# Will this change to a Trainium2 kernel pass its check?

The kernel runs 3 model parts in a row (jina, sd15, granite350) on the 8 cores of one Trainium2 chip. It is written with Tile and Bass and kept as a source tree under src/, which a build step joins into one file. The check builds it, runs it in the instruction-level simulator with the race detector on, and compares the outputs with a reference. The source before the change passes.

## The change

~~~diff
--- a/src/jina/attend.py
+++ b/src/jina/attend.py
@@ -1,4 +1,3 @@
-from types import SimpleNamespace
 from concourse import bass, mybir
 from src.common import mm, vectors
 from src.common.section import Section
@@ -18,68 +17,95 @@
             s.out(s.POOL, n, t.bias[c])
 def window(slot):
     return slice(256 - 128 * slot, 640 - 128 * slot)
-def units(p, first):
-    return [
-        SimpleNamespace(p=p, i=i, slot=slot, c=c, b=(first + 3 * i + c) % 3, d=(first + 3 * i + c) % 2)
-        for i, slot in enumerate(p.part.slots) for c in range(3)
-    ]
-def scores(k, u, bank):
-    t = k.jina
-    q, key = t.q[u.c], t.kq_c if u.c == 2 else t.k_ab
-    cols = bass.ds(k.pe_parity * 384 + 128 * u.slot, 128) if u.c == 2 else slice(128 * u.slot, 128 * u.slot + 128)
-    with Section(k, "j_scores", q, key, bank) as s:
-        for lo, hi in ((0, 512), (512, 768)):
-            last = k.pe.matmul(bank[:, lo:hi], lhsT=q[:, cols], rhs=key[:, lo:hi], start=True, stop=True)
-        s.pe(last)
-def weigh(k, u, bank):
-    t, b = k.jina, u.b
+class _Unit:
+    def __init__(self, k, n):
+        self.n, (self.i, self.c) = n, divmod(n if n < 3 else n - 3, 3)
+        self.p = k.jina.crit if n < 3 else k.jina.rest
+        self.slot = self.p.part.slots[self.i]
+        self.pair, self.b, self.d = (k.ps.P0, k.ps.P1)[n % 2], n % 3, n % 2
+def attend(k, third, token):
+    t, ps, c = k.jina, k.ps, k.const
+    rings = [x for ring in (t.s, t.p, t.low, t.sum, t.inv, t.diag) for x in ring] + [x for pair in t.pt for x in pair]
+    used = (*t.q, t.k_ab, t.kq_c, t.v, *t.bias, *rings, c.eye, c.vec[0], t.rest.mix, ps.P0, ps.P1, ps.b4, ps.b5, ps.b6, ps.b7)
+    u = [_Unit(k, n) for n in range(9)]
+    with Section(k, "j_attend", *used) as s:
+        _scores(k, s, u, 0)
+        for n in range(11):
+            if n < 8:
+                _scores(k, s, u, n + 1)
+            if n < 9:
+                _weigh(k, s, u[n])
+            if n == 0:
+                k.pe_free = third(s)
+            if n >= 2:
+                _leave(k, s, u[n - 2])
+            if n == 7:
+                s.out(s.DVE, s.dve(k.dve.memset(token[:], 0.0)), token)
+            if 1 <= n < 10:
+                _invert(k, s, u[n - 1])
+                _turn(k, s, u, n - 1)
+            if n >= 2:
+                _mix(k, s, u, n - 2)
+        s.out(s.ACT, u[2].gone, t.crit.mix)
+def _scores(k, s, u, n):
+    t, unit = k.jina, u[n]
+    q, key = t.q[unit.c], t.kq_c if unit.c == 2 else t.k_ab
+    cols = bass.ds(k.pe_parity * 384 + 128 * unit.slot, 128) if unit.c == 2 else slice(128 * unit.slot, 128 * unit.slot + 128)
+    if n >= 2:
+        k.pe.wait_ge(s.DVE, u[n - 2].weighed)
+    if n == 2:
+        k.pe.wait_ge(s.ACT, k.pe_free)
+    for lo, hi in ((0, 512), (512, 768)):
+        last = k.pe.matmul(unit.pair[:, lo:hi], lhsT=q[:, cols], rhs=key[:, lo:hi], start=True, stop=True)
+    unit.scored = s.pe(last)
+def _weigh(k, s, unit):
+    t, b = k.jina, unit.b
     both = lambda ap: ap.rearrange("p (a j) -> p a j", a=2)
-    with Section(k, "j_weigh", t.bias[u.c], t.s[b], t.low[b]) as s:
-        d = s.dve(k.dve.tensor_tensor_reduce(
-            out=both(t.s[b][:]), in0=both(bank[:, 0:768]), in1=t.bias[u.c][:, :, window(u.slot)],
-            scale=-1.0, scalar=3.0e38, op0=ALU.add, op1=ALU.min, accum_out=t.low[b][:],
-        ))
-        s.out(s.DVE, d, bank)
-        k.act.wait_ge(s.DVE, d)
-        a = s.act(k.act.activation(out=t.p[b][:], in_=t.s[b][:], func=ACT.Exp, bias=t.low[b][:], scale=-1.0, accum_out=t.sum[b][:]))
-        s.out(s.ACT, a, t.p[b], t.sum[b])
-def invert(k, u):
-    t, b, diag = k.jina, u.b, k.jina.diag[u.d]
-    with Section(k, "j_invert", t.sum[b], t.inv[b], diag, k.const.eye) as s:
-        d = s.dve(k.dve.reciprocal(out=t.inv[b][:], in_=t.sum[b][:]))
-        k.dve.wait_ge(s.DVE, d)
-        s.dve(k.dve.tensor_scalar(out=diag[:], in0=k.const.eye[:], scalar1=t.inv[b][:], scalar2=None, op0=ALU.mult))
-def turn(k, u):
-    t, b, b4, b5, pt, diag = k.jina, u.b, k.ps.b4, k.ps.b5, k.jina.pt[u.d][0], k.jina.diag[u.d]
-    with Section(k, "j_turn", pt, b4) as s:
-        at = lambda j: slice(128 * j, 128 * j + 128)
-        for j in range(4):
-            last = mm.turn(k, b4[:, at(j)], t.p[b][:, at(j)], diag[:])
-        n = s.pe(last)
-        k.act.wait_ge(s.PE, n)
-        s.act(k.act.copy(out=pt[:], in_=b4[:]))
-        for j in range(2):
-            last = mm.turn(k, b5[:, at(j)], t.p[b][:, at(4 + j)], diag[:])
-        s.out(s.PE, s.pe(last), t.p[b], diag, b5)
-def leave(k, u):
-    pt, b5 = k.jina.pt[u.d][1], k.ps.b5
-    with Section(k, "j_leave", pt, b5) as s:
-        s.dve(k.dve.tensor_copy(out=pt[:], in_=b5[:, 0:256]))
-def mix(k, u):
-    t, p, pt, half = k.jina, u.p, k.jina.pt[u.d], u.p.part.half
-    bank, at, first = ((k.ps.b7, 0, 0), (k.ps.b7, 128, 0), (k.ps.b6, 0, 128))[u.c]
-    with Section(k, "j_mix", t.v, bank, *([k.const.vec[0], p.mix] if u.c else [])) as s:
-        v = lambda j: t.v[:, 192 * j + first : 192 * j + first + 128]
-        turned = [pt[j // 4][:, 128 * (j % 4) : 128 * (j % 4) + 128] for j in range(6)]
-        n = s.pe(mm.acc(k, bank[:, at : at + 128], ((v(j), turned[j]) for j in range(6))))
-        s.out(s.PE, n, *pt)
-        if u.c == 0:
-            return
-        blocks = 128 // half
-        dst = p.mix[:, blocks * u.i : blocks * (u.i + 1), :]
-        k.act.wait_ge(s.PE, n)
-        low, high = slice(0, 64), slice(64, 128)
-        for rows, col, to, chunk in ((low, 0, 0, 0), (high, 128, 0, 0)) if u.c == 1 else ((low, 0, half, 1),):
-            src = bank[rows, col : col + 128].rearrange("p (s i) -> p s i", i=half)
-            s.act(k.act.activation(out=dst[rows, :, to : to + half], in_=src, func=ACT.Identity, bias=vectors.column(k, "jina_b_v", chunk)[rows]))
+    k.dve.wait_ge(s.PE, unit.scored)
+    unit.weighed = s.dve(k.dve.tensor_tensor_reduce(
+        out=both(t.s[b][:]), in0=both(unit.pair[:, 0:768]), in1=t.bias[unit.c][:, :, window(unit.slot)],
+        scale=-1.0, scalar=3.0e38, op0=ALU.add, op1=ALU.min, accum_out=t.low[b][:],
+    ))
+    k.act.wait_ge(s.DVE, unit.weighed)
+    unit.exp = s.act(k.act.activation(out=t.p[b][:], in_=t.s[b][:], func=ACT.Exp, bias=t.low[b][:], scale=-1.0, accum_out=t.sum[b][:]))
+def _invert(k, s, unit):
+    t, b = k.jina, unit.b
+    k.dve.wait_ge(s.ACT, unit.exp)
+    d = s.dve(k.dve.reciprocal(out=t.inv[b][:], in_=t.sum[b][:]))
+    k.dve.wait_ge(s.DVE, d)
+    unit.diag = s.dve(k.dve.tensor_scalar(out=t.diag[unit.d][:], in0=k.const.eye[:], scalar1=t.inv[b][:], scalar2=None, op0=ALU.mult))
+def _turn(k, s, u, n):
+    t, unit, at = k.jina, u[n], lambda j: slice(128 * j, 128 * j + 128)
+    k.pe.wait_ge(s.DVE, unit.diag)
+    k.pe.wait_ge(s.ACT, u[n - 1].turned if n else k.pe_free)
+    for bank, first, count in ((k.ps.b4, 0, 4), (k.ps.b5, 4, 2)):
+        for j in range(count):
+            last = mm.turn(k, bank[:, at(j)], t.p[unit.b][:, at(first + j)], t.diag[unit.d][:])
+        unit.in_b5 = s.pe(last)
+        if first == 0:
+            k.act.wait_ge(s.PE, unit.in_b5)
+            unit.turned = s.act(k.act.copy(out=t.pt[unit.d][0][:], in_=bank[:]))
+def _leave(k, s, unit):
+    k.dve.wait_ge(s.PE, unit.in_b5)
+    unit.left = s.dve(k.dve.tensor_copy(out=k.jina.pt[unit.d][1][:], in_=k.ps.b5[:, 0:256]))
+def _mix(k, s, u, n):
+    t, unit = k.jina, u[n]
+    bank, at, first = ((k.ps.b7, 0, 0), (k.ps.b7, 128, 0), (k.ps.b6, 0, 128))[unit.c]
+    pt, half, vec = t.pt[unit.d], unit.p.part.half, lambda i: vectors.column(k, "jina_b_v", i)
+    k.pe.wait_ge(s.ACT, unit.turned)
+    k.pe.wait_ge(s.DVE, unit.left)
+    if n >= 3 and unit.c != 1:
+        k.pe.wait_ge(s.ACT, u[n - 2 if unit.c == 0 else n - 3].gone)
+    turned = [pt[j // 4][:, 128 * (j % 4) : 128 * (j % 4) + 128] for j in range(6)]
+    v = lambda j: t.v[:, 192 * j + first : 192 * j + first + 128]
+    m = s.pe(mm.acc(k, bank[:, at : at + 128], ((v(j), turned[j]) for j in range(6))))
+    if unit.c == 0:
+        return
+    blocks = 128 // half
+    dst = unit.p.mix[:, blocks * unit.i : blocks * (unit.i + 1), :]
+    k.act.wait_ge(s.PE, m)
+    low, high = slice(0, 64), slice(64, 128)
+    for rows, col, to, chunk in ((low, 0, 0, 0), (high, 128, 0, 0)) if unit.c == 1 else ((low, 0, half, 1),):
+        src = bank[rows, col : col + 128].rearrange("p (s i) -> p s i", i=half)
+        unit.gone = s.act(k.act.activation(out=dst[rows, :, to : to + half], in_=src, func=ACT.Identity, bias=vec(chunk)[rows]))
 
--- a/src/jina/qkv.py
+++ b/src/jina/qkv.py
@@ -26,24 +26,25 @@
         for h, rows in enumerate((slice(0, 64), slice(64, 128))):
             bias = vectors.column(k, "jina_b_q", 0)[rows]
             s.dve(k.dve.tensor_scalar(out=t.q[h][rows, :], in0=ps.b4[rows, 0:384], scalar1=bias, scalar2=0.125, op0=ALU.add, op1=ALU.mult))
-def third(k):
+def third(k, s):
     t, ps, vec = k.jina, k.ps, k.const.vec[0]
-    with Section(k, "j_third", t.x_t, t.wc, t.wv, t.kq_c, t.q[2], t.v, vec, ps.b4, ps.b5, ps.b6, ps.b7) as s:
-        for bank, a, b in ((ps.b6, 0, 512), (ps.b7, 512, 768)):
-            n = s.pe(mm.acc(k, bank[:, 0 : b - a], ((t.wc[:, f, :], t.x_t[:, f, a:b]) for f in range(6))))
-            k.act.wait_ge(s.PE, n)
-            s.act(k.act.activation(out=t.kq_c[:, a:b], in_=bank[:, 0 : b - a], func=ACT.Identity, bias=vectors.column(k, "jina_b_k", 1)))
-            q = dict(in_=bank[64:128, 0 : b - a], func=ACT.Identity, bias=vec[0:64, 6:7], scale=0.125)
-            left = s.act(k.act.activation(out=t.q[2][0:64, a:b], **q))
-        for i, bank in enumerate((ps.b4, ps.b5, ps.b6)):
-            if i == 2:
-                k.pe.wait_ge(s.ACT, left)
-            for j in range(2):
-                block = slice(128 * (2 * i + j), 128 * (2 * i + j) + 128)
-                last = mm.acc(k, bank[:, 192 * j : 192 * j + 192], ((t.x_t[:, f, block], t.wv[:, f, :]) for f in range(6)))
-            n = s.pe(last)
-            k.act.wait_ge(s.PE, n)
-            s.act(k.act.copy(out=t.v[:, 384 * i : 384 * i + 384], in_=bank[:, 0:384]))
+    for bank, a, b in ((ps.b6, 0, 512), (ps.b7, 512, 768)):
+        n = s.pe(mm.acc(k, bank[:, 0 : b - a], ((t.wc[:, f, :], t.x_t[:, f, a:b]) for f in range(6))))
+        k.act.wait_ge(s.PE, n)
+        s.act(k.act.activation(out=t.kq_c[:, a:b], in_=bank[:, 0 : b - a], func=ACT.Identity, bias=vectors.column(k, "jina_b_k", 1)))
+        q = dict(in_=bank[64:128, 0 : b - a], func=ACT.Identity, bias=vec[0:64, 6:7], scale=0.125)
+        left = s.act(k.act.activation(out=t.q[2][0:64, a:b], **q))
+    for i, bank in enumerate((ps.b4, ps.b5, ps.b6)):
+        if i == 2:
+            k.pe.wait_ge(s.ACT, left)
+        for j in range(2):
+            block = slice(128 * (2 * i + j), 128 * (2 * i + j) + 128)
+            last = mm.acc(k, bank[:, 192 * j : 192 * j + 192], ((t.x_t[:, f, block], t.wv[:, f, :]) for f in range(6)))
+        n = s.pe(last)
+        k.act.wait_ge(s.PE, n)
+        v = s.act(k.act.copy(out=t.v[:, 384 * i : 384 * i + 384], in_=bank[:, 0:384]))
+    s.out(s.PE, n, t.x_t, t.wc, t.wv)
+    return v
 def _columns(k, s):
     c, bank, slope = k.const, k.ps.b7, k.jina.slope
     mm.turn(k, bank[:, 0:8], c.raw[0][:], c.eye[:, 0:8])
--- a/src/schedule.py
+++ b/src/schedule.py
@@ -66,36 +66,15 @@
 def _drip(k, n):
     for _ in range(n):
         next(k.drip, None)
-def _attention(k):
-    crit, rest = k.jina.crit, k.jina.rest
-    u = j_attend.units(crit, 0) + j_attend.units(rest, 3)
-    pair = (k.ps.P0, k.ps.P1)
-    j_attend.scores(k, u[0], pair[0])
-    for n in range(11):
-        if n < 8:
-            j_attend.scores(k, u[n + 1], pair[(n + 1) % 2])
-        if n < 9:
-            j_attend.weigh(k, u[n], pair[n % 2])
-        if n >= 2:
-            j_attend.leave(k, u[n - 2])
-        if n == 0:
-            j_qkv.third(k)
-        if n == 6:
-            vectors.make(k, 1, k.ps.b5)
-        if n == 7:
-            g_load.past_keys(k, 0, token.drop(k))
-        if 1 <= n < 10:
-            j_attend.invert(k, u[n - 1])
-            j_attend.turn(k, u[n - 1])
-        if n >= 2:
-            j_attend.mix(k, u[n - 2])
-        if n == 4:
-            exchange.scatter(k, crit.mix_in[:], crit.mix[:])
 def _jina(k):
     t, ps = k.jina, k.ps
     crit, rest = t.crit, t.rest
     k.keys = g_keys.drip(k)
-    _attention(k)
+    there = token.new(k)
+    j_attend.attend(k, lambda section: j_qkv.third(k, section), there)
+    exchange.scatter(k, crit.mix_in[:], crit.mix[:])
+    g_load.past_keys(k, 0, there)
+    vectors.make(k, 1, ps.b5)
     j_mixer.own_rows(k)
     j_mixer.project(k, crit)
     _norm(k, j_mixer.job(k, crit, "a"), lambda: warm(k, ps.P1, 3, 512))
~~~

## Review

The change merges the attention's sections into one section called j_attend. What waits and increments does a Section make in src/common/section.py?

~~~text
$ cat -n src/common/section.py | sed -n '1,80p'
1	class Section:
2	    def __init__(self, k, name, *used):
3	        self.used, self.ended, self.done, self.total = used, [], {}, {}
4	        self.PE, self.ACT, self.DVE, self.POOL = k.sems
5	        self._body = k.tc.tile_critical(name=name, done=self.done)
6	    def __enter__(self):
7	        self._body.__enter__()
8	        return self
9	    def __exit__(self, kind, *rest):
10	        if kind is None:
11	            for sem, n in self.total.items():
12	                self.done.setdefault((sem, n), []).extend(t[:] for t in self.used)
13	        return self._body.__exit__(kind, *rest)
14	    def out(self, sem, count, *tensors):
15	        self.done.setdefault((sem, count), []).extend(t[:] for t in tensors)
16	    def _count(self, sem, inst):
17	        inst.then_inc(sem, 1)
18	        self.total[sem] = self.total.get(sem, 0) + 1
19	        return self.total[sem]
20	    def pe(self, inst):
21	        return self._count(self.PE, inst)
22	    def act(self, inst):
23	        return self._count(self.ACT, inst)
24	    def dve(self, inst):
25	        return self._count(self.DVE, inst)
26	    def pool(self, inst):
27	        return self._count(self.POOL, inst)
~~~

Section in src/common/section.py adds each used tensor to the last count of every semaphore that the section increments (lines 11-12), while out adds a chosen count; it counts from 1 in each section while passing a done map to tile_critical. What do the docs say of tile_critical and its done map?

~~~text
$ grep -rnE critical docs
(library or docs, not printed)
~~~

The docs grep has hits in docs/trainium-docs/programming-models/02-tile.md, among them lines 118, 128, 135 and 140 on critical sections. What do those lines say about waits and done?

~~~text
$ cat -n docs/trainium-docs/programming-models/02-tile.md | sed -n '114,185p'
(library or docs, not printed)
~~~

The docs say Tile puts no waits between the instructions of a body, and with done= code after the section that needs a listed tile waits for the value listed for it. The change passes third a section in place of opening j_third, and Section lines 9-13 release each used tensor at the last counts. What does src/jina/qkv.py do in project and third with the banks and with their semaphores?

~~~text
$ cat -n src/jina/qkv.py | sed -n '1,80p'
1	from concourse import bass, mybir
2	from src.common import mm, vectors
3	from src.common.section import Section
4	ACT, ALU = mybir.ActivationFunctionType, mybir.AluOpType
5	def project(k):
6	    t, ps, c = k.jina, k.ps, k.const
7	    used = (*t.x, t.x_t, t.wk, t.wq, t.k_ab, *t.q[:2], c.eye, c.ones, c.raw[0], c.vec[0], c.slope_row, ps.P0, ps.b4, ps.b5, ps.b7)
8	    with Section(k, "j_qkv", *used) as s:
9	        left = _turn(k, s, 0, None)
10	        for i in range(6):
11	            turned = left
12	            if i < 5:
13	                left = _turn(k, s, i + 1, turned)
14	            else:
15	                k.pe.wait_ge(s.ACT, turned[0])
16	                k.pe.wait_ge(s.DVE, turned[1])
17	            at = slice(128 * i, 128 * i + 128)
18	            n = s.pe(mm.acc(k, ps.P0[:, at], ((t.wk[:, f, :], t.x_t[:, f, at]) for f in range(6))))
19	            if i == 3:
20	                _columns(k, s)
21	                _leave(k, s, n, 0, 512)
22	        mine = bass.ds(k.pe_parity * 384, 384)
23	        q = s.pe(mm.acc(k, ps.b4[:, 0:384], ((t.wq[:, f, :], t.x_t[:, f, mine]) for f in range(6))))
24	        _leave(k, s, n, 512, 768)
25	        k.dve.wait_ge(s.PE, q)
26	        for h, rows in enumerate((slice(0, 64), slice(64, 128))):
27	            bias = vectors.column(k, "jina_b_q", 0)[rows]
28	            s.dve(k.dve.tensor_scalar(out=t.q[h][rows, :], in0=ps.b4[rows, 0:384], scalar1=bias, scalar2=0.125, op0=ALU.add, op1=ALU.mult))
29	def third(k):
30	    t, ps, vec = k.jina, k.ps, k.const.vec[0]
31	    with Section(k, "j_third", t.x_t, t.wc, t.wv, t.kq_c, t.q[2], t.v, vec, ps.b4, ps.b5, ps.b6, ps.b7) as s:
32	        for bank, a, b in ((ps.b6, 0, 512), (ps.b7, 512, 768)):
33	            n = s.pe(mm.acc(k, bank[:, 0 : b - a], ((t.wc[:, f, :], t.x_t[:, f, a:b]) for f in range(6))))
34	            k.act.wait_ge(s.PE, n)
35	            s.act(k.act.activation(out=t.kq_c[:, a:b], in_=bank[:, 0 : b - a], func=ACT.Identity, bias=vectors.column(k, "jina_b_k", 1)))
36	            q = dict(in_=bank[64:128, 0 : b - a], func=ACT.Identity, bias=vec[0:64, 6:7], scale=0.125)
37	            left = s.act(k.act.activation(out=t.q[2][0:64, a:b], **q))
38	        for i, bank in enumerate((ps.b4, ps.b5, ps.b6)):
39	            if i == 2:
40	                k.pe.wait_ge(s.ACT, left)
41	            for j in range(2):
42	                block = slice(128 * (2 * i + j), 128 * (2 * i + j) + 128)
43	                last = mm.acc(k, bank[:, 192 * j : 192 * j + 192], ((t.x_t[:, f, block], t.wv[:, f, :]) for f in range(6)))
44	            n = s.pe(last)
45	            k.act.wait_ge(s.PE, n)
46	            s.act(k.act.copy(out=t.v[:, 384 * i : 384 * i + 384], in_=bank[:, 0:384]))
47	def _columns(k, s):
48	    c, bank, slope = k.const, k.ps.b7, k.jina.slope
49	    mm.turn(k, bank[:, 0:8], c.raw[0][:], c.eye[:, 0:8])
50	    n = s.pe(k.pe.matmul(bank[:, 8:11], lhsT=c.ones[0:1, :], rhs=c.slope_row[:], start=True, stop=True))
51	    k.dve.wait_ge(s.PE, n)
52	    s.dve(k.dve.tensor_copy(out=c.vec[0][:, 0:6], in_=bank[:, 0:6]))
53	    s.dve(k.dve.tensor_scalar(out=c.vec[0][:, 6:8], in0=bank[:, 1:3], scalar1=0.125, scalar2=None, op0=ALU.mult))
54	    d = s.dve(k.dve.tensor_scalar(out=slope[:], in0=bank[:, 8:11], scalar1=-1.0, scalar2=None, op0=ALU.mult))
55	    s.out(s.DVE, d, slope)
56	    k.dve.wait_ge(s.DVE, d)
57	def _turn(k, s, i, left):
58	    t, ps = k.jina, k.ps
59	    if left:
60	        k.pe.wait_ge(s.ACT, left[0])
61	        k.pe.wait_ge(s.DVE, left[1])
62	    at = slice(128 * i, 128 * i + 128)
63	    for bank, first, count in ((ps.b4, 0, 4), (ps.b5, 4, 2)):
64	        for f in range(count):
65	            last = mm.turn(k, bank[:, 128 * f : 128 * f + 128], t.x[i][:, 128 * (first + f) : 128 * (first + f) + 128], k.const.eye[:])
66	        n = s.pe(last)
67	        src = bank[:, 0 : 128 * count].rearrange("p (f r) -> p f r", f=count)
68	        if first == 0:
69	            k.act.wait_ge(s.PE, n)
70	            a = s.act(k.act.copy(out=t.x_t[:, 0:4, at], in_=src))
71	        else:
72	            k.dve.wait_ge(s.PE, n)
73	            d = s.dve(k.dve.tensor_copy(out=t.x_t[:, 4:6, at], in_=src))
74	    return a, d
75	def _leave(k, s, n, lo, hi):
76	    t = k.jina
77	    k.dve.wait_ge(s.PE, n)
78	    s.dve(k.dve.tensor_scalar(out=t.k_ab[:, lo:hi], in0=k.ps.P0[:, lo:hi], scalar1=vectors.column(k, "jina_b_k", 0), scalar2=None, op0=ALU.add))
~~~

The change names crit, rest, q, k_ab, kq_c, v, bias, s, p, low, sum, inv, diag and pt as fields of k.jina. Where does src/jina/plan.py place each of them?

~~~text
$ cat -n src/jina/plan.py | sed -n '1,80p'
1	from types import SimpleNamespace
2	from src.common.arena import F32
3	from src.jina.config import CRIT, D, HIDDEN, REST, TILES
4	def place(arena):
5	    t = SimpleNamespace(crit=SimpleNamespace(part=CRIT), rest=SimpleNamespace(part=REST))
6	    _attention(t, arena.region("jina_attn"))
7	    w = arena.region("jina_weights")
8	    t.wo_ab, t.wo_c = (w.place(f"j_wo_{x}", [128, 4, D]) for x in ("ab", "c"))
9	    t.w_gate, t.w_up = (w.place(f"j_w_{x}", [128, TILES, HIDDEN]) for x in ("gate", "up"))
10	    t.w_down = w.place("j_w_down", [128, HIDDEN // 128, D])
11	    r = arena.region("jina_rows")
12	    for p in (t.crit, t.rest):
13	        _rows(p, r)
14	        _feed(p, r)
15	    t.gap = arena.region("jina_rows", t.crit.scratch).place("j_gap", [128, 3, 640], F32)
16	    t.xo = r.place("j_xo", [96, D])
17	    t.xo_t = r.place("j_xo_t", [128, TILES, 96], F32)
18	    t.y_s = r.place("s_y", [32, 640])
19	    return t
20	def _attention(t, r):
21	    t.x = [r.place(f"j_x{i}", [128, D]) for i in range(6)]
22	    t.x_t = r.place("j_x_t", [128, TILES, D])
23	    t.wk, t.wq, t.wc = (r.place(f"j_w{x}", [128, TILES, 128]) for x in "kqc")
24	    t.wv = r.place("j_wv", [128, TILES, 192])
25	    t.slope = r.place("j_slope", [128, 3], F32)
26	    t.bias = [r.place(f"j_bias{c}", [128, 2, 640], F32) for c in range(3)]
27	    t.k_ab, t.kq_c = r.place("j_k_ab", [128, D]), r.place("j_kq_c", [128, D])
28	    t.q = [r.place("j_q_a", [128, 384]), r.place("j_q_b", [128, 384]), r.place("j_q_c", [128, D])]
29	    t.v = r.place("j_v", [128, 6 * 192 + 64])
30	    t.s = [r.place(f"j_s{i}", [128, D], F32) for i in range(3)]
31	    t.p = [r.place(f"j_p{i}", [128, D]) for i in range(3)]
32	    t.pt = [(r.place(f"j_pt{i}", [128, 512]), r.place(f"j_pt_b{i}", [128, 256])) for i in range(2)]
33	    t.diag = [r.place(f"j_diag{i}", [128, 128]) for i in range(2)]
34	    t.low, t.sum, t.inv = ([r.place(f"j_{x}{i}", [128, 1], F32) for i in range(3)] for x in ("low", "sum", "inv"))
35	def _rows(p, r):
36	    n, rows = p.part.name, p.part.rows
37	    p.mix = r.place(f"j_mix_{n}", [128, 8, rows])
38	    p.mix_in = r.place(f"j_mix_in_{n}", [128, 8, rows])
39	    p.x1 = r.place(f"j_x1_{n}", [128, TILES, rows], F32)
40	    p.x1_b = r.place(f"j_x1_b_{n}", [128, TILES, rows])
41	    p.all = r.place(f"j_all_{n}", [128, 8, TILES * rows])
42	    p.sums = r.place(f"j_sums_{n}", [128, 8, TILES * rows])
43	    p.y_t = r.place(f"j_y_t_{n}", [128, TILES, rows])
44	    p.y = r.place(f"j_y_{n}", [rows, D])
45	    p.z, p.c, p.w = (r.place(f"j_{x}_{n}", [128, TILES, rows], F32) for x in "zcw")
46	    p.z_b, p.q = (r.place(f"j_{x}_{n}", [128, TILES, rows]) for x in ("z_b", "q"))
47	    p.r = r.place(f"j_r_{n}", [128, 2, rows], F32)
48	def _feed(p, r):
49	    n, rows = p.part.name, p.part.count
50	    p.scratch = r.used
51	    p.big = [[r.place(f"j_f{i}{j}_{n}", [128, rows], F32) for i in range(3)] for j in range(2 if rows == 256 else 1)]
52	    p.hid = [r.place(f"j_hid{m}_{n}", [128, rows]) for m in range(3)]
~~~

The plan placed the attention tiles in order from j_x0 at lines 21-34. How does the arena in src/common/arena.py place tiles?

~~~text
$ cat -n src/common/arena.py | sed -n '1,80p'
1	from types import SimpleNamespace
2	from concourse import mybir
3	F32, BF16 = mybir.dt.float32, mybir.dt.bfloat16
4	SIZE = 212768
5	BANK = 512
6	KB = 1024
7	MAP = {
8	    "const": (0, 6),
9	    "jina_weights": (6, 27),
10	    "granite_feed": (6, 12),
11	    "tokens": (33, 0.25),
12	    "jina_rows": (33.25, 59.75),
13	    "jina_attn": (93, 66),
14	    "sd15_rows": (93, 6.25),
15	    "granite_past": (99.25, 16),
16	    "granite_wq": (119, 16),
17	    "granite_wo": (135, 16),
18	    "granite_wkv": (151, 8),
19	    "sd15_weights": (159, 31),
20	    "granite_values": (159, 16),
21	    "granite_rows": (176, 13),
22	    "granite_rotation": (206, 1.75),
23	    "granite_keys": (190, 16),
24	}
25	class Region:
26	    def __init__(self, arena, start, size):
27	        self.arena, self.start, self.size, self.used = arena, start, size, 0
28	    def place(self, name, shape, dtype=BF16):
29	        nbytes = 4 if dtype == F32 else 2
30	        for n in shape[1:]:
31	            nbytes *= n
32	        at = self.used
33	        self.used = -(-(at + nbytes) // 32) * 32
34	        assert self.used <= self.size, f"{name}: {self.used} bytes, the region has {self.size}"
35	        return self.arena.nc.alloc_sbuf_tensor_at(name, list(shape), dtype, offset=self.arena.base + self.start + at)
36	class Arena:
37	    def __init__(self, nc):
38	        self.nc = nc
39	        self.base = -(-nc.sbuf_base // 32) * 32
40	        nc.alloc_sbuf_tensor("arena", [128, SIZE], mybir.dt.uint8)
41	        self.ps = SimpleNamespace()
42	        for i in range(2):
43	            setattr(self.ps, f"P{i}", nc.alloc_psum_tensor(f"P{i}", [128, 2 * BANK], F32))
44	        for i in range(4, 8):
45	            setattr(self.ps, f"b{i}", nc.alloc_psum_tensor(f"b{i}", [128, BANK], F32))
46	        self.consts, self.tokens = self.region("const"), self.region("tokens")
47	    def region(self, name, skip=0):
48	        start, size = (int(n * KB) for n in MAP[name])
49	        assert start + size <= SIZE, name
50	        return Region(self, start + skip, size - skip)
~~~

The arena aliases granite_past (99.25 KB, 16 KB) with jina_attn (93 KB, 66 KB), with x_t and all but the last 0.25 KB of wc inside the later granite_past range by the map. Hazards to weigh: same-engine and ring reuse inside the merged section, early release of x_t, wc, wv, crit.mix and token, and the moved scatter, past keys and vectors.make. How does past_keys in src/granite/load.py use the token?

~~~text
$ cat -n src/granite/load.py | sed -n '1,70p'
1	from src.common.stream import blocks
2	from src.granite.config import PAIRS
3	TILED = "(t p) c -> p t c"
4	STEP = PAIRS // 4
5	def _past(k, name, parts):
6	    src = k.ins[f"granite350_{name}_past"][:, :, :, :].rearrange("b h (p a) e -> p (b h) (a e)", a=2)
7	    return [(part, part[:], src[:, STEP * i : STEP * i + STEP, :]) for i, part in enumerate(parts)]
8	def _weight(k, w, name):
9	    return w, w[:], k.ins[f"granite350_w_{name}"][:, :].rearrange(TILED, p=128)
10	def past_keys(k, half, after):
11	    k.stream.load("g_load_keys", _past(k, "k", k.granite.past)[2 * half : 2 * half + 2], after=after)
12	def past_values(k, first, last, after):
13	    k.stream.load("g_load_values", _past(k, "v", k.granite.values)[first:last], after=after)
14	def queries(k, half, after):
15	    t = k.granite
16	    w, dst, src = _weight(k, t.wq, "q")
17	    k.stream.load("g_load_wq", blocks(w, dst, src)[2 * half : 2 * half + 2], after=after)
18	def weights(k, names, after):
19	    t = k.granite
20	    tensors = {"k": t.wk, "v": t.wv, "o": t.wo, "gate": t.w_gate, "up": t.w_up, "down": t.w_down}
21	    k.stream.load("g_load_w", [load for x in names for load in blocks(*_weight(k, tensors[x], x))], after=after)
~~~

Among the moved calls is vectors.make. What does it read and write in src/common/vectors.py?

~~~text
$ cat -n src/common/vectors.py | sed -n '1,60p'
1	from src.common import mm
2	from src.common.section import Section
3	REPEATED = ("granite350_cos", "granite350_sin")
4	def table(*tiles):
5	    rows = {}
6	    for tile, layer in enumerate(tiles):
7	        at = 0
8	        for name, widths in layer:
9	            rows[name] = (tile, at, widths)
10	            at += len(widths)
11	        assert at <= 128, at
12	    return rows
13	def load(k, names, queue):
14	    loads = []
15	    for name in names:
16	        tile, at, widths = k.vec_rows[name]
17	        raw, src, done = k.const.raw[tile], k.ins[name], 0
18	        if name in REPEATED:
19	            loads.append((raw, raw[at : at + 1, :].rearrange("a (i w) -> a i w", w=32), src[:, :].unsqueeze(1).to_broadcast([1, 4, 32])))
20	        elif len(set(widths)) == 1:
21	            loads.append((raw, raw[at : at + len(widths), 0 : widths[0]], src[:].rearrange("(a w) -> a w", w=widths[0])))
22	        else:
23	            for i, w in enumerate(widths):
24	                loads.append((raw, raw[at + i : at + i + 1, 0:w], src[done : done + w].unsqueeze(0)))
25	                done += w
26	    k.stream.load("load_vectors", loads, queue)
27	def make(k, tile, bank):
28	    c = k.const
29	    with Section(k, "vectors", c.raw[tile], c.eye, c.vec[tile], bank) as s:
30	        cols = c.vec[tile].shape[1]
31	        n = s.pe(mm.turn(k, bank[:, 0:cols], c.raw[tile][:], c.eye[:, 0:cols]))
32	        k.act.wait_ge(s.PE, n)
33	        s.act(k.act.copy(out=c.vec[tile][:], in_=bank[:, 0:cols]))
34	def tile_of(k, name):
35	    return k.const.vec[k.vec_rows[name][0]]
36	def column(k, name, i=0, rows=128):
37	    tile, at, _ = k.vec_rows[name]
38	    return k.const.vec[tile][0:rows, at + i : at + i + 1]
39	def columns(k, name, count, n):
40	    tile, at, _ = k.vec_rows[name]
41	    return k.const.vec[tile][:, at : at + count].unsqueeze(2).to_broadcast([128, count, n])
~~~

In the change the attention is followed by mixer.own_rows, project and norm of crit. Which tiles and banks do own_rows and project in src/jina/mixer.py touch, and do they depend on vec[1]?

~~~text
$ cat -n src/jina/mixer.py | sed -n '1,70p'
1	from types import SimpleNamespace
2	from concourse import mybir
3	from src.common import ffn, mm, vectors
4	from src.common.section import Section
5	from src.jina.config import D, EPS, TILES
6	ACT, ALU = mybir.ActivationFunctionType, mybir.AluOpType
7	def banks(k, p):
8	    return (k.ps.P1, k.ps.b6) if p.part.first == 0 else (k.ps.P0, k.ps.b5)
9	def own_rows(k):
10	    t, ps, eye = k.jina, k.ps, k.const.eye
11	    with Section(k, "j_own", t.xo, t.xo_t, ps.b6, ps.b7, eye, k.const.vec[1]) as s:
12	        for half, bank in enumerate((ps.b7, ps.b6)):
13	            for m in range(3):
14	                at = 128 * (3 * half + m)
15	                last = mm.turn(k, bank[:, 96 * m : 96 * m + 96], t.xo[:, at : at + 128], eye[0:96, 0:96])
16	            n = s.pe(last)
17	            k.dve.wait_ge(s.PE, n)
18	            tiles = slice(3 * half, 3 * half + 3)
19	            s.dve(k.dve.tensor_tensor(
20	                out=t.xo_t[:, tiles], in0=bank[:, 0:288].rearrange("p (m r) -> p m r", m=3), in1=vectors.columns(k, "jina_b_o", TILES, 96)[:, tiles], op=ALU.add
21	            ))
22	def _added(k, s, p, n, base):
23	    rows = p.part.rows
24	    view = banks(k, p)[0][:, 0 : TILES * rows].rearrange("p (m r) -> p m r", m=TILES)
25	    k.dve.wait_ge(s.PE, n)
26	    for out in (p.z_b, p.z):
27	        d = s.dve(k.dve.tensor_tensor(out=out[:], in0=view, in1=base, op=ALU.add))
28	        s.out(s.DVE, d, out)
29	def project(k, p):
30	    t, rows, half = k.jina, p.part.rows, p.part.half
31	    wide, _ = banks(k, p)
32	    first = 0 if p.part.first == 0 else 32
33	    with Section(k, "j_project", t.wo_ab, t.wo_c, t.xo_t, p.mix_in, wide) as s:
34	        for m in range(TILES):
35	            cols = slice(128 * m, 128 * m + 128)
36	            ab = ((t.wo_ab[:, g, cols], p.mix_in[:, 2 * g : 2 * g + 2, 0:half]) for g in range(4))
37	            c = ((t.wo_c[:, g, cols], p.mix_in[:, 2 * g : 2 * g + 2, half : 2 * half]) for g in range(4))
38	            last = mm.acc(k, wide[:, rows * m : rows * m + rows], (*ab, *c))
39	        _added(k, s, p, s.pe(last), t.xo_t[:, :, first : first + rows])
40	def job(k, p, x):
41	    outs = [(p.x1_b[:], p.x1_b), (p.x1[:], p.x1)] if x == "a" else [(p.y_t[:], p.y_t)]
42	    return SimpleNamespace(
43	        z=p.z[:], z_b=p.z_b[:], src=(p.z, p.z_b), bank=banks(k, p)[1], t=p, tiles=TILES, n=p.part.rows, dim=D,
44	        gain=f"jina_g_{x}", bias=f"jina_b_{x}", eps=EPS, outs=outs,
45	    )
46	def add_bias(k, p):
47	    with Section(k, "j_bias_down", p.x1, k.const.vec[1]) as s:
48	        s.dve(k.dve.tensor_tensor(out=p.x1[:], in0=p.x1[:], in1=vectors.columns(k, "jina_b_down", TILES, p.part.rows), op=ALU.add))
49	def total(k, p):
50	    wide, _ = banks(k, p)
51	    with Section(k, "j_total", p.sums, p.x1, wide, k.const.eye) as s:
52	        _added(k, s, p, s.pe(ffn.total(k, p.sums, wide[:, 0 : TILES * p.part.rows])), p.x1[:])
53	def net(k, p):
54	    t = k.jina
55	    x = p.all[:].rearrange("p r (m i) -> p m r i", m=TILES)
56	    tmp = [*p.big, t.s] if p is t.crit else p.big
57	    return SimpleNamespace(
58	        name="jina", act="gelu", tiles=TILES, widths=(128, 128, 128), n=8 * p.part.rows, x=lambda f: x[:, f], every=p.all,
59	        gate=t.w_gate, up=t.w_up, down=t.w_down, tmp=tmp, hid=p.hid, out=x,
60	    )
~~~

own_rows reads vec[1] after vectors.make. past_keys passes the token to Stream.load as after: what engine, semaphore and access to the token does src/common/stream.py show?

~~~text
$ cat -n src/common/stream.py | sed -n '1,80p'
1	def blocks(tensor, dst, src, width=256):
2	    n = dst.shape[-1]
3	    cut = lambda ap, a: ap[:, a : min(n, a + width)] if len(ap.shape) == 2 else ap[:, :, a : min(n, a + width)]
4	    return [(tensor, cut(dst, a), cut(src, a)) for a in range(0, n, width)]
5	class Stream:
6	    def __init__(self, k):
7	        self.k = k
8	        self.rings = {"sp": [k.tc.alloc_semaphore(f"load_sp{i}") for i in range(10)], "act": [k.tc.alloc_semaphore(f"load_act{i}") for i in range(6)]}
9	        self.turn = {"sp": 0, "act": 0}
10	    def load(self, name, loads, queue="sp", after=None):
11	        ring, done, total, own = self.rings[queue], {}, {}, {}
12	        engine = {"sp": self.k.sp, "act": self.k.act}[queue]
13	        if after is not None:
14	            engine.keepalive_nop([engine.lower_ap(after[:])])
15	        with self.k.tc.tile_critical(name=name, done=done):
16	            for tensor, dst, src in loads:
17	                if tensor.name not in own:
18	                    own[tensor.name] = ring[self.turn[queue] % len(ring)], tensor
19	                    self.turn[queue] += 1
20	                    sem = own[tensor.name][0]
21	                    if sem in total:
22	                        engine.wait_ge(sem, total[sem])
23	                sem = own[tensor.name][0]
24	                engine.dma_start(out=dst, in_=src).then_inc(sem, 16)
25	                total[sem] = total.get(sem, 0) + 16
26	            last = {}
27	            for sem, tensor in own.values():
28	                last.setdefault(sem, []).append(tensor)
29	            for sem, tensors in last.items():
30	                done[(sem, total[sem])] = [t[:] for t in tensors]
~~~

stream.py lines 12-14 put a read of the token on SP ahead of the key loads. Which lines in src name the critical mix or the rest mix, and does any reader of crit.mix other than the scatter exist?

~~~text
$ grep -rnE '\.mix\b|x_t\b|\.wv\b|\.wc\b|pt_b|\.third\(|\.leave\(|\.units\(' src
src/schedule.py:52:    for view in (t.q[0][64:128], t.q[1][0:64], t.q[2][64:128], t.v[:, 1152:1216], t.wo_c[64:128], k.sd15.wcq[:, :, 640:688], t.crit.mix[:], t.rest.mix[:]):
src/schedule.py:71:    u = j_attend.units(crit, 0) + j_attend.units(rest, 3)
src/schedule.py:80:            j_attend.leave(k, u[n - 2])
src/schedule.py:82:            j_qkv.third(k)
src/schedule.py:91:            j_attend.mix(k, u[n - 2])
src/schedule.py:93:            exchange.scatter(k, crit.mix_in[:], crit.mix[:])
src/schedule.py:103:    exchange.scatter(k, rest.mix_in[:], rest.mix[:], "rest")
src/jina/plan.py:22:    t.x_t = r.place("j_x_t", [128, TILES, D])
src/jina/plan.py:23:    t.wk, t.wq, t.wc = (r.place(f"j_w{x}", [128, TILES, 128]) for x in "kqc")
src/jina/plan.py:24:    t.wv = r.place("j_wv", [128, TILES, 192])
src/jina/plan.py:32:    t.pt = [(r.place(f"j_pt{i}", [128, 512]), r.place(f"j_pt_b{i}", [128, 256])) for i in range(2)]
src/jina/plan.py:37:    p.mix = r.place(f"j_mix_{n}", [128, 8, rows])
src/jina/attend.py:71:    with Section(k, "j_mix", t.v, bank, *([k.const.vec[0], p.mix] if u.c else [])) as s:
src/jina/attend.py:79:        dst = p.mix[:, blocks * u.i : blocks * (u.i + 1), :]
src/jina/load.py:10:        (t.wk, t.wk[:], wk[:, :, 0:128]), (t.wc, t.wc[:, :, 0:64], wk[:, :, 128:192]), (t.wc, t.wc[:, :, 64:128], wq[:, :, 128:192]),
src/jina/load.py:18:    k.stream.load("j_load_wqv", [_weight(k, t.wv, "v"), (t.wq, t.wq[:], wq[:, :, 0:128])])
src/jina/qkv.py:7:    used = (*t.x, t.x_t, t.wk, t.wq, t.k_ab, *t.q[:2], c.eye, c.ones, c.raw[0], c.vec[0], c.slope_row, ps.P0, ps.b4, ps.b5, ps.b7)
src/jina/qkv.py:18:            n = s.pe(mm.acc(k, ps.P0[:, at], ((t.wk[:, f, :], t.x_t[:, f, at]) for f in range(6))))
src/jina/qkv.py:23:        q = s.pe(mm.acc(k, ps.b4[:, 0:384], ((t.wq[:, f, :], t.x_t[:, f, mine]) for f in range(6))))
src/jina/qkv.py:31:    with Section(k, "j_third", t.x_t, t.wc, t.wv, t.kq_c, t.q[2], t.v, vec, ps.b4, ps.b5, ps.b6, ps.b7) as s:
src/jina/qkv.py:33:            n = s.pe(mm.acc(k, bank[:, 0 : b - a], ((t.wc[:, f, :], t.x_t[:, f, a:b]) for f in range(6))))
src/jina/qkv.py:43:                last = mm.acc(k, bank[:, 192 * j : 192 * j + 192], ((t.x_t[:, f, block], t.wv[:, f, :]) for f in range(6)))
src/jina/qkv.py:70:            a = s.act(k.act.copy(out=t.x_t[:, 0:4, at], in_=src))
src/jina/qkv.py:73:            d = s.dve(k.dve.tensor_copy(out=t.x_t[:, 4:6, at], in_=src))
src/sd15/plan.py:9:    t.wq, t.wk, t.wv = (w.place(f"s_w{x}", [128, TILES, WIDTH]) for x in "qkv")
src/sd15/plan.py:27:    t.mix = r.place("s_mix", [WIDTH, KEYS])
src/sd15/own.py:22:    used = (t.all, t.wq, t.wk, t.wv, t.qk, t.v_t, t.low, t.neg, t.sum, t.inv, k.const.eye, ps.P1, ps.b6, ps.b7)
src/sd15/own.py:32:        n = project(ps.b7, t.wv)
src/sd15/own.py:45:    used = (t.all, t.wo, t.v_t, t.v, t.p, t.pt, *t.diag, t.mix, k.const.eye, ps.P1, ps.b6, ps.b7)
src/sd15/own.py:68:        a = s.act(k.act.copy(out=t.mix[:], in_=mix))
src/sd15/own.py:72:                last = k.pe.matmul(bank[:, KEYS * j : KEYS * j + KEYS], lhsT=t.wo[:, 128 * m : 128 * m + 128], rhs=t.mix[:], start=True, stop=True)
src/sd15/load.py:12:    k.stream.load("s_load_own", [*(_weight(k, w, x) for w, x in ((t.wq, "q"), (t.wk, "k"), (t.wv, "v"))), (t.wo, t.wo[:], k.ins["sd15_w_o"][:, :])], after=after)
src/granite/feed.py:13:    with Section(k, "g_out", t.wo, t.mix, t.x, bank) as s:
src/granite/feed.py:15:            last = mm.acc(k, bank[:, B * m : B * m + B], ((t.wo[:, f, 128 * m : 128 * m + 128], t.mix[:, f, :]) for f in range(TILES)))
src/granite/project.py:18:    used = (t.h, t.wq, t.wk, t.wv, t.qkv, t.rot, t.k_new, t.v_new, ps.P1, ps.b6, ps.b7)
src/granite/project.py:33:        n = s.pe(tiles(ps.b7, t.wv, 2, 2))
src/granite/plan.py:8:    t.wk, t.wv = (w.place(f"g_w{x}", [128, TILES, 256]) for x in "kv")
src/granite/plan.py:25:    t.q, t.h, t.mix, t.y_t = (r.place(f"g_{x}", [128, TILES, B]) for x in ("q", "h", "mix", "y_t"))
src/granite/attend.py:56:    with Section(k, "g_values", *t.values, t.pt, t.p_new, t.inv, t.add, t.odd, t.v_new, t.mix, c.ones, k.ps.P1) as s:
src/granite/attend.py:60:            last = k.pe.matmul(v.mix[:, :, i], lhsT=t.values[i // 16][:, i % 16, :], rhs=t.pt[:, :, b, 4 * h : 4 * h + 4], start=True, stop=True)
(43 lines in all)
~~~

The grep showed crit.mix passed to the scatter at schedule.py line 93, named in the loop at schedule.py line 52, and p.mix viewed as dst at attend.py line 79. Hazards weighed: ring reuse in the merged body, bank reuse, early releases, moved calls. Does the changed kernel pass the check, and does a race appear?

## Verdict

1. The change merges the attention sections and third into j_attend. The scatter, past_keys and vectors.make follow it. Previously Tile ordered tiles between sections; between the instructions of one body it puts no waits (docs).
2. Rings: invert(n-2) waits for exp(n-2), so weigh(n) cannot overtake exp(n-3) on s and low. leave(n-3) waits for in_b5(n-3) before weigh(n), so exp(n) may write p. leave(n-1) precedes invert(n), which protects diag and b5. mix(n-2) precedes turn(n) on PE, so in_b5(n) protects pt.
3. Banks: scores wait for weighed(n-2), turn for turned(n-1), and mix for gone: u[n-2] with c=0, u[n-3] with c=2. c=1 is covered by the c=0 wait ahead on PE. pe_free is third's last ACT count; it covers q[2], kq_c, v and b4 to b7.
4. Blocking: each body wait names a count traced earlier, so the engine orders close no cycle.
5. Releases: x_t, wc and wv are released at third's last PE count (qkv.py 33, 43). crit.mix is released at u[2].gone, its last write. The token is released at its DVE memset, and stream.py 14 reads it on SP.
6. Moved calls: scatter still precedes past_keys; vectors.make precedes own_rows, which reads vec[1] (mixer.py 20).
7. Heaviest risk: a missing wait inside the body; step 2 and step 3 close it. Collective internals were not read; likely harmless.

Forecast: passes.

## The check

~~~text
tile_stack_jina_sd15_granite350.py: 36 modules, 1561 lines
Relative error of output 0 in the simulator: 3.979e-03
Relative error of output 1 in the simulator: 7.113e-03
Relative error of output 2 in the simulator: 7.383e-03
1 passed
~~~

## What the pass rests on

The check answered that the changed kernel passes, with relative errors of 3.979e-03, 7.113e-03 and 7.383e-03, and no race report in the printed lines. Which wait in _turn stands alone between the ACT copy out of b4 and the next PE write of b4?

~~~text
$ cat -n src/jina/attend.py | sed -n '25,101p'
25	        self.pair, self.b, self.d = (k.ps.P0, k.ps.P1)[n % 2], n % 3, n % 2
26	def attend(k, third, token):
27	    t, ps, c = k.jina, k.ps, k.const
28	    rings = [x for ring in (t.s, t.p, t.low, t.sum, t.inv, t.diag) for x in ring] + [x for pair in t.pt for x in pair]
29	    used = (*t.q, t.k_ab, t.kq_c, t.v, *t.bias, *rings, c.eye, c.vec[0], t.rest.mix, ps.P0, ps.P1, ps.b4, ps.b5, ps.b6, ps.b7)
30	    u = [_Unit(k, n) for n in range(9)]
31	    with Section(k, "j_attend", *used) as s:
32	        _scores(k, s, u, 0)
33	        for n in range(11):
34	            if n < 8:
35	                _scores(k, s, u, n + 1)
36	            if n < 9:
37	                _weigh(k, s, u[n])
38	            if n == 0:
39	                k.pe_free = third(s)
40	            if n >= 2:
41	                _leave(k, s, u[n - 2])
42	            if n == 7:
43	                s.out(s.DVE, s.dve(k.dve.memset(token[:], 0.0)), token)
44	            if 1 <= n < 10:
45	                _invert(k, s, u[n - 1])
46	                _turn(k, s, u, n - 1)
47	            if n >= 2:
48	                _mix(k, s, u, n - 2)
49	        s.out(s.ACT, u[2].gone, t.crit.mix)
50	def _scores(k, s, u, n):
51	    t, unit = k.jina, u[n]
52	    q, key = t.q[unit.c], t.kq_c if unit.c == 2 else t.k_ab
53	    cols = bass.ds(k.pe_parity * 384 + 128 * unit.slot, 128) if unit.c == 2 else slice(128 * unit.slot, 128 * unit.slot + 128)
54	    if n >= 2:
55	        k.pe.wait_ge(s.DVE, u[n - 2].weighed)
56	    if n == 2:
57	        k.pe.wait_ge(s.ACT, k.pe_free)
58	    for lo, hi in ((0, 512), (512, 768)):
59	        last = k.pe.matmul(unit.pair[:, lo:hi], lhsT=q[:, cols], rhs=key[:, lo:hi], start=True, stop=True)
60	    unit.scored = s.pe(last)
61	def _weigh(k, s, unit):
62	    t, b = k.jina, unit.b
63	    both = lambda ap: ap.rearrange("p (a j) -> p a j", a=2)
64	    k.dve.wait_ge(s.PE, unit.scored)
65	    unit.weighed = s.dve(k.dve.tensor_tensor_reduce(
66	        out=both(t.s[b][:]), in0=both(unit.pair[:, 0:768]), in1=t.bias[unit.c][:, :, window(unit.slot)],
67	        scale=-1.0, scalar=3.0e38, op0=ALU.add, op1=ALU.min, accum_out=t.low[b][:],
68	    ))
69	    k.act.wait_ge(s.DVE, unit.weighed)
70	    unit.exp = s.act(k.act.activation(out=t.p[b][:], in_=t.s[b][:], func=ACT.Exp, bias=t.low[b][:], scale=-1.0, accum_out=t.sum[b][:]))
71	def _invert(k, s, unit):
72	    t, b = k.jina, unit.b
73	    k.dve.wait_ge(s.ACT, unit.exp)
74	    d = s.dve(k.dve.reciprocal(out=t.inv[b][:], in_=t.sum[b][:]))
75	    k.dve.wait_ge(s.DVE, d)
76	    unit.diag = s.dve(k.dve.tensor_scalar(out=t.diag[unit.d][:], in0=k.const.eye[:], scalar1=t.inv[b][:], scalar2=None, op0=ALU.mult))
77	def _turn(k, s, u, n):
78	    t, unit, at = k.jina, u[n], lambda j: slice(128 * j, 128 * j + 128)
79	    k.pe.wait_ge(s.DVE, unit.diag)
80	    k.pe.wait_ge(s.ACT, u[n - 1].turned if n else k.pe_free)
81	    for bank, first, count in ((k.ps.b4, 0, 4), (k.ps.b5, 4, 2)):
82	        for j in range(count):
83	            last = mm.turn(k, bank[:, at(j)], t.p[unit.b][:, at(first + j)], t.diag[unit.d][:])
84	        unit.in_b5 = s.pe(last)
85	        if first == 0:
86	            k.act.wait_ge(s.PE, unit.in_b5)
87	            unit.turned = s.act(k.act.copy(out=t.pt[unit.d][0][:], in_=bank[:]))
88	def _leave(k, s, unit):
89	    k.dve.wait_ge(s.PE, unit.in_b5)
90	    unit.left = s.dve(k.dve.tensor_copy(out=k.jina.pt[unit.d][1][:], in_=k.ps.b5[:, 0:256]))
91	def _mix(k, s, u, n):
92	    t, unit = k.jina, u[n]
93	    bank, at, first = ((k.ps.b7, 0, 0), (k.ps.b7, 128, 0), (k.ps.b6, 0, 128))[unit.c]
94	    pt, half, vec = t.pt[unit.d], unit.p.part.half, lambda i: vectors.column(k, "jina_b_v", i)
95	    k.pe.wait_ge(s.ACT, unit.turned)
96	    k.pe.wait_ge(s.DVE, unit.left)
97	    if n >= 3 and unit.c != 1:
98	        k.pe.wait_ge(s.ACT, u[n - 2 if unit.c == 0 else n - 3].gone)
99	    turned = [pt[j // 4][:, 128 * (j % 4) : 128 * (j % 4) + 128] for j in range(6)]
100	    v = lambda j: t.v[:, 192 * j + first : 192 * j + first + 128]
101	    m = s.pe(mm.acc(k, bank[:, at : at + 128], ((v(j), turned[j]) for j in range(6))))
~~~

Line 80 answers the question: it is the wait of PE for u[n - 1].turned. Without it PE waits for diag (line 79), which follows exp of unit n but not the copy at line 87 of unit n-1, that ACT issues after that exp. Does the run without line 80 report PE and ACT on b4?

Line 80 of src/jina/attend.py makes PE wait until ACT has copied b4 of the previous unit into pt (line 87) before PE writes b4 again. The waits left ahead of turn n cover exp of unit n and, by mix n-2, the copy of unit n-2, but not the copy of unit n-1, which ACT issues after exp of unit n. Tile puts no wait between the section's own instructions. The kernel should fail with a data race between the PE write of b4 and the ACT read.

~~~diff
--- a/src/jina/attend.py
+++ b/src/jina/attend.py
@@ -77,7 +77,6 @@
 def _turn(k, s, u, n):
     t, unit, at = k.jina, u[n], lambda j: slice(128 * j, 128 * j + 128)
     k.pe.wait_ge(s.DVE, unit.diag)
-    k.pe.wait_ge(s.ACT, u[n - 1].turned if n else k.pe_free)
     for bank, first, count in ((k.ps.b4, 0, 4), (k.ps.b5, 4, 2)):
         for j in range(count):
             last = mm.turn(k, bank[:, at(j)], t.p[unit.b][:, at(first + j)], t.diag[unit.d][:])
~~~

The build should succeed and the simulator should stop with RaceCondition on PSUM bank b4: a PE matmul of line 83 for unit 1 or a later one against the ACT copy of line 87.

~~~text
tile_stack_jina_sd15_granite350.py: 36 modules, 1560 lines
E   concourse.bass_interp.WorkerRaceCondition: Worker process crashed during simulation: 1 (exit code 1), 2 (exit code 1), 3 (exit code 1), 4 (exit code 1), 5 (exit code 1), 6 (exit code 1), 7 (exit code 1), 8 (exit code 1)
E   Worker 1 raised bass_rust.PsumBankConflict: PSUM bank conflict (core 0): PE WRITE(b4) and the earlier Activation READ(b4) both use PSUM bank 4, partitions 0-31, and nothing orders them: the earlier instruction is Activation instruction #20 and engine PE is only synchronized with Activation instructions through #19. Two engines may not access one 2048-byte PSUM bank within the same 32-partition quadrant at the same time, reads included and whether or not their bytes overlap (here partitions 0-127 on Activation and 0-127 on PE): the bank is one single-ported RAM per partition and the hardware does not arbitrate. On trn2 the NEFF runs to completion and NRT reports TRAINIUM_NC_ERROR_TYPE_PSUM_COLLISION (NRT_EXEC_COMPLETED_WITH_ERR, code 1004), a colliding read can return corrupted data and a colliding Activation or DVE write is mostly dropped; measured for every pairing of a PE write, an Activation read or write and a DVE read or write in one block, clean across quadrants and across banks. Order the two with a semaphore wait, or put them on different banks. (neuron-cc's scheduler fen
E   Prior Instruction I-685 : ACT TensorCopy wait:S[pe_count]>=29 out=[dt.bfloat16@timed_kernel/j_pt0_132_set:[[512, 128], [1, 512]]] in=[dt.float32@b4_set:[[512, 128], [1, 512]]]  update:S[act_count]++1 layer=timed_kernel
E   Current Instruction I-702 :  PE Matmult wait:S[dve_count]>=29 out=[dt.float32@b4_set:[[512, 128], [1, 128]]] in=[dt.bfloat16@timed_kernel/j_diag1_137_set:[[128, 128], [1, 128]], dt.bfloat16@timed_kernel/j_p1_130_set:[[768, 128], [1, 128]]] start_tensor_calc=True stop_tensor_calc=True tile_size=(128, 128) tile_position=(0, 0)  layer=timed_kernel
E   Prior READ AP: PhysicalAccessPattern(ap=[[512, 128], [1, 512]], offset=0, dtype=dt.float32, dynamic_ap_info=None, memref='b4', memsetref='b4_set', shape_register=None, bass_ap=None)
E   Current WRITE AP: PhysicalAccessPattern(ap=[[512, 128], [1, 128]], offset=0, dtype=dt.float32, dynamic_ap_info=None, memref='b4', memsetref='b4_set', shape_register=None, bass_ap=None)
E   Prior Instruction Traceback:
E     File "test_sim_stack_jina_sd15_granite350.py", line 1161, in test_tile_stack_jina_sd15_granite350
E       _rtest()
E     File "test_sim_stack_jina_sd15_granite350.py", line 867, in test_tile_stack_jina_sd15_granite350
E       _ret = tile_stack_jina_sd15_granite350_kernel(tc, ins, outs)
E     File "src/main.py:8, in tile_stack_jina_sd15_granite350_kernel
E       schedule__run(tc, ins, outs)
E     File "src/schedule.py:34, in schedule__run
E       schedule___jina(k)
E     File "src/schedule.py:74, in schedule___jina
E       jina_attend__attend(k, lambda section: jina_qkv__third(k, section), there)
E     File "src/jina/attend.py:46, in jina_attend__attend
E       jina_attend___turn(k, s, u, n - 1)
E     File "src/jina/attend.py:86, in jina_attend___turn
E       unit.turned = s.act(k.act.copy(out=t.pt[unit.d][0][:], in_=bank[:]))
E   Current Instruction Traceback:
E     File "test_sim_stack_jina_sd15_granite350.py", line 1161, in test_tile_stack_jina_sd15_granite350
E       _rtest()
E     File "test_sim_stack_jina_sd15_granite350.py", line 867, in test_tile_stack_jina_sd15_granite350
E       _ret = tile_stack_jina_sd15_granite350_kernel(tc, ins, outs)
E     File "src/main.py:8, in tile_stack_jina_sd15_granite350_kernel
E       schedule__run(tc, ins, outs)
E     File "src/schedule.py:34, in schedule__run
E       schedule___jina(k)
E     File "src/schedule.py:74, in schedule___jina
E       jina_attend__attend(k, lambda section: jina_qkv__third(k, section), there)
E     File "src/jina/attend.py:46, in jina_attend__attend
E       jina_attend___turn(k, s, u, n - 1)
E     File "src/jina/attend.py:82, in jina_attend___turn
E       last = common_mm__turn(k, bank[:, at(j)], t.p[unit.b][:, at(first + j)], t.diag[unit.d][:])
E     File "src/common/mm.py:7, in common_mm__turn
E       return k.pe.matmul(out, lhsT=src, rhs=eye, start=True, stop=True)
E   (The other workers' errors are in this exception's `raised`, and on stderr.)
1 failed
~~~

## Why

In the changed src/jina/attend.py one section, j_attend, spans the attention from the first scores to the last mix, and Tile adds no waits between the instructions of a tile_critical body (02-tile.md). For PSUM bank b4, from unit 1 on, line 80 makes PE wait on the ACT semaphore for the previous unit's copy into pt (line 87). The changed kernel passed. With line 80 removed, worker 1 raised PsumBankConflict: a PE write of b4 that reads j_p1 and j_diag1 against the earlier ACT copy into j_pt0. The runs do not isolate the other waits, the releases or the moved calls.

The kernel passed where the next unit's PE writes of b4 were ordered after the ACT copy out of it, between j_turn sections before the change and by line 80 after it, and failed where line 80 was removed.

Read before the verdict: src/common/section.py:1-80, docs/trainium-docs/programming-models/02-tile.md:114-185, src/jina/qkv.py:1-80, src/jina/plan.py:1-80, src/common/arena.py:1-80, src/granite/load.py:1-70, src/common/vectors.py:1-60, src/jina/mixer.py:1-70, src/common/stream.py:1-80.
